# Will this change to a Trainium2 kernel pass its check?

The kernel runs 3 model parts in a row (whispd, granmoe, helium) on the 8 cores of one Trainium2 chip. It is written with Tile and Bass and kept as a source tree under src/, which a build step joins into one file. The check builds it, runs it in the instruction-level simulator with the race detector on, and compares the outputs with a reference. The source before the change passes.

## The change

~~~diff
--- a/src/common/stream.py
+++ b/src/common/stream.py
@@ -2,7 +2,7 @@
 from src.common import order
 from src.common.dt import nbytes
 RING = 16
-WINDOW = 900 * 1024
+WINDOW = 850_000
 class Load(NamedTuple):
     buf: str
     src: object
@@ -24,7 +24,6 @@
         self.k, self.loads, self.next, self.count = k, list(loads), 0, 0
         self.held = None
         self.sems = [k.tc.alloc_semaphore(f"load{i}") for i in range(RING)]
-        self.issued = []
     def advance(self):
         k = self.k
         while self.next < len(self.loads):
@@ -38,29 +37,24 @@
             if not k.arena.open(one.buf):
                 return
             first = self.next
-            self.next += 1
-            while self.next < len(self.loads) and self.joins(self.loads[first], self.loads[self.next]):
+            while self.next < len(self.loads) and getattr(self.loads[self.next], "buf", None) == one.buf:
                 self.next += 1
             self.issue(self.loads[first:self.next])
-    def joins(self, first, one):
-        return isinstance(one, Load) and one.buf == first.buf and max(first.size, one.size) < 180_000
     def issue(self, parts):
         k, sem = self.k, self.sems[self.count % RING]
         self.count += 1
-        tile, size = k[parts[0].buf], sum(one.size for one in parts)
-        room = self.room(size)
+        tile = k[parts[0].buf]
         with k.tc.tile_critical(name=f"load_{parts[0].buf}", done={(sem, 16 * len(parts)): [tile[:]]}) as section:
-            for one in parts:
+            for n, one in enumerate(parts):
+                self.wait_for_room(sem, parts[:n], one.size)
                 getattr(k.nc, one.queue).dma_start(out=tile[one.part], in_=one.src).then_inc(sem, 16)
-        for earlier in (room, self.held):
-            if earlier is not None:
-                order.after(k, section, earlier, "loads wait for room or for an exchange")
-        self.held = None
-        self.issued.append((size, tile[parts[-1].part]))
-    def room(self, size):
-        for before, place in reversed(self.issued):
-            size += before
+            self.wait_for_room(sem, parts, parts[-1].size)
+        if self.held is not None:
+            order.after(k, section, self.held, "loads wait for the exchange")
+            self.held = None
+    def wait_for_room(self, sem, issued, size):
+        for n in range(len(issued), 0, -1):
+            size += issued[n - 1].size
             if size > WINDOW:
-                sync = self.k.nc.sync
-                return sync.keepalive_nop([sync.lower_ap(place)])
+                return self.k.nc.sync.wait_ge(sem, 16 * n)
 
~~~

## Review

In src/common/stream.py the diff joins all successive loads of one buffer in one critical section and replaces the room nops by waits on the load semaphore inside it. This look reads the whole file before the change: how are the loads described, and how are the semaphores of the ring reused?

~~~text
$ cat -n src/common/stream.py | sed -n '1,70p'
1	from typing import NamedTuple
2	from src.common import order
3	from src.common.dt import nbytes
4	RING = 16
5	WINDOW = 900 * 1024
6	class Load(NamedTuple):
7	    buf: str
8	    src: object
9	    part: object = slice(None)
10	    queue: str = "sync"
11	    @property
12	    def size(self):
13	        return self.src.shape[0] * nbytes(self.src.shape, self.src.dtype)
14	class Gate(NamedTuple):
15	    mark: str
16	def pieces(one, count):
17	    n = one.src.shape[1] // count
18	    assert n * count == one.src.shape[1], one.buf
19	    for i in range(count):
20	        cut = (slice(None), slice(i * n, (i + 1) * n))
21	        yield one._replace(src=one.src[cut], part=cut)
22	class Stream:
23	    def __init__(self, k, loads):
24	        self.k, self.loads, self.next, self.count = k, list(loads), 0, 0
25	        self.held = None
26	        self.sems = [k.tc.alloc_semaphore(f"load{i}") for i in range(RING)]
27	        self.issued = []
28	    def advance(self):
29	        k = self.k
30	        while self.next < len(self.loads):
31	            one = self.loads[self.next]
32	            if isinstance(one, Gate):
33	                if one.mark not in k.marks:
34	                    return
35	                self.held = k.marks[one.mark]
36	                self.next += 1
37	                continue
38	            if not k.arena.open(one.buf):
39	                return
40	            first = self.next
41	            self.next += 1
42	            while self.next < len(self.loads) and self.joins(self.loads[first], self.loads[self.next]):
43	                self.next += 1
44	            self.issue(self.loads[first:self.next])
45	    def joins(self, first, one):
46	        return isinstance(one, Load) and one.buf == first.buf and max(first.size, one.size) < 180_000
47	    def issue(self, parts):
48	        k, sem = self.k, self.sems[self.count % RING]
49	        self.count += 1
50	        tile, size = k[parts[0].buf], sum(one.size for one in parts)
51	        room = self.room(size)
52	        with k.tc.tile_critical(name=f"load_{parts[0].buf}", done={(sem, 16 * len(parts)): [tile[:]]}) as section:
53	            for one in parts:
54	                getattr(k.nc, one.queue).dma_start(out=tile[one.part], in_=one.src).then_inc(sem, 16)
55	        for earlier in (room, self.held):
56	            if earlier is not None:
57	                order.after(k, section, earlier, "loads wait for room or for an exchange")
58	        self.held = None
59	        self.issued.append((size, tile[parts[-1].part]))
60	    def room(self, size):
61	        for before, place in reversed(self.issued):
62	            size += before
63	            if size > WINDOW:
64	                sync = self.k.nc.sync
65	                return sync.keepalive_nop([sync.lower_ap(place)])
~~~

The file showed that a Load has a queue field with the default sync, that sixteen semaphores rotate, and that only pieces smaller than 180,000 bytes shared one section before the change. Following Load, pieces and Stream from that file: where is each load built, in how many pieces, and on which queue?

~~~text
$ grep -rnE 'Load\(|pieces\(|Stream\(|Gate\(|\.advance\(|queue' src
src/schedule.py:29:    yield Gate("helium")
src/schedule.py:35:    k.stream = stream.Stream(k, loads(k))
src/schedule.py:122:        k.stream.advance()
src/schedule.py:147:    k.stream.advance()
src/common/ctx.py:13:        self.stream.advance()
src/common/stream.py:6:class Load(NamedTuple):
src/common/stream.py:10:    queue: str = "sync"
src/common/stream.py:14:class Gate(NamedTuple):
src/common/stream.py:16:def pieces(one, count):
src/common/stream.py:54:                getattr(k.nc, one.queue).dma_start(out=tile[one.part], in_=one.src).then_inc(sem, 16)
src/common/vectors.py:35:            yield Load(group.name + "_b", src[:].rearrange("(p c) -> p c", p=P), (slice(None), slice(at, at + v.tiles)))
src/common/vectors.py:37:            yield Load(group.name + "_b", src[:].rearrange("(r c) -> r c", c=P), slice(at, at + v.tiles))
src/common/vectors.py:39:            yield Load(group.name + "_b", src[:].rearrange("(r c) -> r c", r=1), slice(i, i + 1))
src/whispd/loads.py:9:    return Load(f"b{name}_row", k.ins[f"whispd_b_{name}"][:].rearrange("(r c) -> r c", r=1))
src/whispd/loads.py:12:    first = Load(f"w{name}A", w.rearrange("(g j) n -> j g n", j=COLS)[:128])
src/whispd/loads.py:14:    return first, [Load(f"w{name}B", third[h, 128:], slice(64 * h, 64 * h + 64)) for h in range(2)]
src/whispd/loads.py:19:    yield Load("x2", x[:2 * LOW, :].rearrange("(i t) d -> t i d", i=2), slice(0, LOW))
src/whispd/loads.py:20:    yield Load("x2", x[2 * LOW:, :].rearrange("(i t) d -> t i d", i=2), slice(LOW, HALF), "scalar")
src/whispd/loads.py:21:    yield from (one._replace(queue="scalar") for one in vectors.loads(k, inward))
src/whispd/loads.py:22:    yield Load("wq", wide(w["q"]))
src/whispd/loads.py:23:    yield Load("wk", wide(w["k"]))
src/whispd/loads.py:25:    yield Load("wv", wide(w["v"]))
src/whispd/loads.py:27:    yield from pieces(Load("mem0", mem[:, :3, :]), 3)
src/whispd/loads.py:28:    yield Load("wck", wide(w["ck"]))
src/whispd/loads.py:29:    yield from pieces(Load("mem1", mem[:, 3:, :]), 3)
src/whispd/loads.py:32:    yield from pieces(heads(k, "o")[0], 4)
src/whispd/loads.py:39:    yield Load("wcv", wide(k.ins["whispd_w_cv"]))
src/whispd/loads.py:40:    yield Load("wcq", rows(k.ins["whispd_w_cq"]))
src/whispd/loads.py:42:    yield from (*pieces(first, 4), *third)
src/whispd/loads.py:44:        yield from pieces(Load(f"w{n}", rows(k.ins[f"whispd_w_{n}"])), 6)
src/granmoe/loads.py:6:            yield Gate(part[1:-1])
src/granmoe/loads.py:9:        yield from pieces(Load("w" + part, src), 4)
src/granmoe/loads.py:11:    yield Load("gates", k.ins["granmoe_gates"][:, :])
src/helium/loads.py:4:        yield Load("trig", k.ins[f"helium_{n}"][:, :], slice(i, i + 1))
src/helium/loads.py:6:    yield from pieces(Load(f"{n}past", k.ins[f"helium_{n}_past"][:, 0, :, :].rearrange("b s e -> s b e")), 4)
src/helium/loads.py:9:        yield from pieces(Load(f"hw{n}", k.ins[f"helium_w_{n}"][:, :].rearrange("(k p) n -> p k n", p=128)), 4 if n in "qo" else 2)
~~~

The grep gave the builders: one queue for most loads, the scalar queue for the second x2 part and for the vectors of line 21. This look reads src/whispd/loads.py, to which the grep pointed: which tiles come in several pieces?

~~~text
$ cat -n src/whispd/loads.py | sed -n '1,46p'
1	from src.common import vectors
2	from src.common.stream import Load, pieces
3	from src.whispd.config import COLS, HALF, KT, LOW, VECTORS
4	def wide(w):
5	    return w[:, :].rearrange("(p c) n -> p c n", c=KT)
6	def rows(w):
7	    return w[:, :].rearrange("(k p) n -> p k n", p=128)
8	def row(k, name):
9	    return Load(f"b{name}_row", k.ins[f"whispd_b_{name}"][:].rearrange("(r c) -> r c", r=1))
10	def heads(k, name):
11	    w = k.ins[f"whispd_w_{name}"][:, :]
12	    first = Load(f"w{name}A", w.rearrange("(g j) n -> j g n", j=COLS)[:128])
13	    third = w.rearrange("(i h j) n -> h j i n", h=2, j=COLS)
14	    return first, [Load(f"w{name}B", third[h, 128:], slice(64 * h, 64 * h + 64)) for h in range(2)]
15	def loads(k):
16	    w = {n: k.ins[f"whispd_w_{n}"] for n in ("q", "k", "v", "ck")}
17	    x, mem = k.ins["whispd_x"], rows(k.ins["whispd_mem"])
18	    inward, qk, _ = VECTORS
19	    yield Load("x2", x[:2 * LOW, :].rearrange("(i t) d -> t i d", i=2), slice(0, LOW))
20	    yield Load("x2", x[2 * LOW:, :].rearrange("(i t) d -> t i d", i=2), slice(LOW, HALF), "scalar")
21	    yield from (one._replace(queue="scalar") for one in vectors.loads(k, inward))
22	    yield Load("wq", wide(w["q"]))
23	    yield Load("wk", wide(w["k"]))
24	    yield from vectors.loads(k, qk)
25	    yield Load("wv", wide(w["v"]))
26	    yield row(k, "v")
27	    yield from pieces(Load("mem0", mem[:, :3, :]), 3)
28	    yield Load("wck", wide(w["ck"]))
29	    yield from pieces(Load("mem1", mem[:, 3:, :]), 3)
30	    yield row(k, "cv")
31	    yield row(k, "o")
32	    yield from pieces(heads(k, "o")[0], 4)
33	def small(k):
34	    yield from vectors.loads(k, VECTORS[2])
35	    yield row(k, "co")
36	    yield row(k, "down")._replace(buf="x_2b", part=slice(HALF, HALF + 1))
37	def second(k):
38	    yield from heads(k, "o")[1]
39	    yield Load("wcv", wide(k.ins["whispd_w_cv"]))
40	    yield Load("wcq", rows(k.ins["whispd_w_cq"]))
41	    first, third = heads(k, "co")
42	    yield from (*pieces(first, 4), *third)
43	    for n in ("up", "down"):
44	        yield from pieces(Load(f"w{n}", rows(k.ins[f"whispd_w_{n}"])), 6)
~~~

The listing of src/common/stream.py showed that the size of a Load comes from nbytes, imported there from src/common/dt.py. Beside the loads, the byte count decides whether a wait is issued: where is nbytes defined, and which constants give the widths of the weights?

~~~text
$ grep -rnE 'def nbytes|return .*(size|prod)|^(COLS|LOW|HALF|P|DM|D|FF|H|E|HD|ROWS|[A-Z_]+) ?=|^[A-Z, ]+ = ' src
src/schedule.py:11:STAGES = ["w_in", "w_qkv", "w_self", "w_mix1", "w_out1", "w_cq", "w_cross", "w_mix2", "w_out2", "w_up", "w_down", "w_sum",
src/schedule.py:13:GROUPS = [*wconfig.VECTORS, *hconfig.VECTORS]
src/schedule.py:14:SHARDS = {**wconfig.SHARDS, **gconfig.SHARDS, **hconfig.SHARDS}
src/common/ids.py:8:HALF, ROW = range(2)
src/common/arena.py:3:LIMIT = 200 * 1024
src/common/arena.py:4:STEP = 64
src/common/banks.py:2:BANK = 2048
src/common/stream.py:4:RING = 16
src/common/stream.py:5:WINDOW = 900 * 1024
src/common/stream.py:46:        return isinstance(one, Load) and one.buf == first.buf and max(first.size, one.size) < 180_000
src/common/order.py:2:SYNC = mybir.DependencyInfo(mybir.DependencyClass.Sync, mybir.DependencyReason.DATA)
src/common/dt.py:4:ACT = mybir.ActivationFunctionType
src/common/dt.py:5:ALU = mybir.AluOpType
src/common/dt.py:6:X = mybir.AxisListType.X
src/common/dt.py:7:XY = mybir.AxisListType.XY
src/common/dt.py:8:CORES = 8
src/common/dt.py:9:GROUP = [list(range(CORES))]
src/common/dt.py:10:P = 128
src/common/dt.py:11:def nbytes(shape, dtype):
src/common/consts.py:3:EPS = (1e-05, 1e-06)
src/common/consts.py:4:MASKED = -1e30
src/common/vectors.py:11:        return -(-self.size // P)
src/common/vectors.py:25:        return (self.columns, P) if self.major == "c" else (len(self.vecs), self.vecs[0].size)
src/common/exchange.py:6:ARRIVED, SENT = range(2)
src/common/exchange.py:7:HALF_ENGINES = (0x000F, 0x0F00, 0x00F0, 0xF000)
src/common/norms.py:2:TABLES = "natural_log_exp_and_others"
src/whispd/cross_attn.py:6:PE_STEPS = "s00 s10 s01 s20 s11 w00 w01 w02 s21 w10 w11 w12 w20 w21 w22 m0 m1 m2"
src/whispd/cross_attn.py:7:ACT_STEPS = "x00 x01 x02 x10 x11 x12 x20 x21 x22"
src/whispd/cross_attn.py:8:DVE_STEPS = "v00 v10 v01 g0 v20 v11 g1 v21 g2 r0 d0 r1 d1 r2 d2"
src/whispd/cross_attn.py:9:SCORES = ["00", "10", "01", "20", "11", "21"]
src/whispd/config.py:3:T, D, S, HID = 192, 768, 1536, 3072
src/whispd/config.py:4:HALF = T // 2
src/whispd/config.py:5:LOW = 64
src/whispd/config.py:6:GROUPS, HEADS, E = 4, 3, 64
src/whispd/config.py:7:COLS = HEADS * E
src/whispd/config.py:8:KT = D // 128
src/whispd/config.py:9:LN_EPS = 1e-05
src/whispd/config.py:10:SCALE = 0.125
src/whispd/config.py:11:FF = HID // GROUPS
src/whispd/config.py:12:SHARDS = {
(80 lines in all)
~~~

The two looks gave D 768, HID 3072, GROUPS 4 and the six pieces of the up and down weights at src/whispd/loads.py 43-44, but not the body of nbytes nor the types. The grep pointed to SHARDS in src/whispd/config.py, line 12: which constants and shards give the shapes of the weights?

~~~text
$ cat -n src/whispd/config.py | sed -n '1,60p'
1	from src.common.ids import SPLIT2, SPLIT4
2	from src.common.vectors import Group, Vec
3	T, D, S, HID = 192, 768, 1536, 3072
4	HALF = T // 2
5	LOW = 64
6	GROUPS, HEADS, E = 4, 3, 64
7	COLS = HEADS * E
8	KT = D // 128
9	LN_EPS = 1e-05
10	SCALE = 0.125
11	FF = HID // GROUPS
12	SHARDS = {
13	    **{f"whispd_w_{n}": (None, SPLIT4) for n in ("q", "k", "v", "cq", "ck", "cv", "up")},
14	    **{f"whispd_b_{n}": (SPLIT4,) for n in ("q", "k", "v", "cq", "ck", "cv", "up")},
15	    "whispd_w_down": (SPLIT4, None),
16	    "whispd_mem": (SPLIT2, None),
17	}
18	VECTORS = [
19	    Group("vec_in", tuple(Vec(f"whispd_{n}", D) for n in ("g_a", "b_a"))),
20	    Group("vec_qk", tuple(Vec(f"whispd_b_{n}", COLS, "r") for n in ("q", "k", "ck", "cq"))),
21	    Group("vec_w", tuple(Vec(f"whispd_{n}", D, "c") for n in ("g_c", "b_c", "g_m", "b_m", "b_up"))),
22	]
~~~

The size property of Load rests on nbytes, which the grep placed at src/common/dt.py line 11. Beside the shapes, the body decides whether a size is that of one partition row or of the whole transfer: what does nbytes multiply?

~~~text
$ cat -n src/common/dt.py | sed -n '1,25p'
1	from concourse import mybir
2	F32 = mybir.dt.float32
3	BF16 = mybir.dt.bfloat16
4	ACT = mybir.ActivationFunctionType
5	ALU = mybir.AluOpType
6	X = mybir.AxisListType.X
7	XY = mybir.AxisListType.XY
8	CORES = 8
9	GROUP = [list(range(CORES))]
10	P = 128
11	def nbytes(shape, dtype):
12	    n = mybir.dt.size(dtype)
13	    for d in shape[1:]:
14	        n *= d
15	    return n
~~~

The grep over src also pointed to src/schedule.py, where line 35 builds the Stream and lines 122 and 147 advance it. In what order do the load lists follow each other?

~~~text
$ cat -n src/schedule.py | sed -n '1,60p'
1	from concourse.mybir import EngineType
2	from src.common import consts, ids, norms, stream, vectors, warm
3	from src.common.background import Background
4	from src.common.dt import ACT
5	from src.common.exchange import opened
6	from src.common.stream import Gate
7	from src.granmoe import config as gconfig, enter as genter, experts, loads as gloads, plan as gplan, result as gresult, select
8	from src.helium import attn, config as hconfig, enter as henter, loads as hloads, out as hout, past, plan as hplan, qkv as hqkv, rope
9	from src.whispd import config as wconfig, cross_attn, enter, ffn, loads as wloads, masks, memory, mix, plan, qkv, result, self_attn
10	from src.whispd.out_proj import Out
11	STAGES = ["w_in", "w_qkv", "w_self", "w_mix1", "w_out1", "w_cq", "w_cross", "w_mix2", "w_out2", "w_up", "w_down", "w_sum",
12	          "g_in", "g_exp", "g_mix", "h_in", "h_qkv", "h_attn", "h_mix", "h_out", "end"]
13	GROUPS = [*wconfig.VECTORS, *hconfig.VECTORS]
14	SHARDS = {**wconfig.SHARDS, **gconfig.SHARDS, **hconfig.SHARDS}
15	def bufs():
16	    small = [*consts.bufs("w_in", "end"), *ids.bufs("w_in", "end"), *vectors.bufs(GROUPS, "w_in", "h_in")]
17	    return [*small, *plan.BUFS, *gplan.BUFS, *hplan.BUFS]
18	def loads(k):
19	    yield from wloads.loads(k)
20	    yield from hloads.trig(k)
21	    yield from wloads.small(k)
22	    for group in hconfig.VECTORS:
23	        yield from vectors.loads(k, group)
24	    yield from gloads.gates(k)
25	    yield from wloads.second(k)
26	    yield from hloads.past(k, "k")
27	    yield from gloads.loads(k, "g0 u0 d0 g1 u1 d1 g2 u2 d2 g3 u3 d3")
28	    yield from hloads.weights(k, "kv")
29	    yield Gate("helium")
30	    yield from hloads.weights(k, "q")
31	    yield from hloads.past(k, "v")
32	    yield from hloads.weights(k, "o")
33	def setup(k):
34	    k.vec = vectors.Vectors(k, GROUPS)
35	    k.stream = stream.Stream(k, loads(k))
36	    consts.zeros(k)
37	    k.ids = ids.Ids(k.nc)
38	    k.stage("w_in")
39	    k.nc.scalar.preload_act_table_set(norms.TABLES)
40	    consts.make(k)
41	def self_setup(k):
42	    g = k.nc.gpsimd
43	    masks.run(k)
44	    k.vec.widen(wconfig.VECTORS[0])
45	    qkv.set_ones(k, k["v1"])
46	    g.memset(k["pT1"][:, :, 96:], 0.0)
47	def late_setup(k):
48	    g = k.nc.gpsimd
49	    qkv.set_ones(k, k["cv0"])
50	    consts.diagonal(k, "minus_ident", -1.0)
51	    ids.load(k)
52	def self_attention(k, bg):
53	    with opened(k, k["rx1"][:], stream="half", among_all=False) as x:
54	        k.stage("w_qkv")
55	        qkv.run(k, lambda: k.vec.widen(wconfig.VECTORS[1], 4))
56	        late_setup(k)
57	        k.stage("w_self")
58	        self_attn.run(k, bg)
59	        memory.value_bias(k, 2)
60	        k.stage("w_mix1")
~~~

Sizes count the whole transfer, and the up and down pieces are 128 x 768 elements, 196,608 bytes if two bytes each, so a fifth piece gives 983,040 against 850,000 and waits for 16 with four out. Open hazards: a wait that later pieces' increments can meet, reuse of a ring semaphore without a clear, a blocked sync engine, lost room across tiles. How do the docs treat semaphore waits on queued DMAs?

~~~text
$ grep -rnE '[Ss]emaphore race|same queue|in order|out of order|tile_critical|done=|wait_ge|ambigu' docs
(library or docs, not printed)
~~~

The docs grep pointed to docs/trainium-docs/programming-models/02-tile.md, lines 147 to 162: counts run from the section's entry and reach the body's own wait_ge, which bears on reuse of a ring semaphore. Beside it stand the rules for done=: does a wait for less than the listed count stand as valid, and what does the next section do at entry?

~~~text
$ cat -n docs/trainium-docs/programming-models/02-tile.md | sed -n '116,170p'
(library or docs, not printed)
~~~

The docs grep also showed that a DMA's full increment must arrive before its data counts as landed, and that earlier writes on a queue may end late. With four pieces out, 16 can be made of several pieces' increments. This grep asks the library: which rule of the race detector names a semaphore whose increments are not ordered with a wait?

~~~text
$ grep -rnE '[Ss]emaphore.{0,40}[Rr]ace|[Rr]ace.{0,40}[Ss]emaphore|unordered inc|concurrent.{0,30}increment|increments?.{0,60}(race|unordered|ambigu|different)|partial.{0,30}(wait|inc)' lib/concourse
(library or docs, not printed)
~~~

The docs lines closed ring reuse: the entry count is added to the body's own waits, and an increment waits for the previous section's count. They did not show a ban on a partial wait. The library grep gave no rule text but pointed to lib/concourse/race_detector.pyi, line 42: what does its stub say of a wait that several DMAs' increments can meet?

~~~text
$ cat -n lib/concourse/race_detector.pyi | sed -n '1,80p'
(library or docs, not printed)
~~~

The stub names the SemaphoreRace class but gives no rule for it. The earlier docs grep pointed to docs/trainium-docs/programming-models/01-bass.md, lines 194 to 284, with waits on one DMA semaphore at rising counts. Those waits have the form of the new wait_for_room: does the page allow a wait for 16 while more DMAs on that semaphore are under way?

~~~text
$ cat -n docs/trainium-docs/programming-models/01-bass.md | sed -n '184,262p'
(library or docs, not printed)
~~~

The lines read did not state whether a wait for 16 may stand while other DMAs on the semaphore are under way; the example there waits at counts that the kernel paces. That hazard stays open and weighs most. The question for the check is whether the detector rejects such a wait.

## Verdict

1. The change replaces the nops of room(), which held a section until an earlier tile part had landed, by wait_ge(sem, 16 * n) inside the section. It also joins pieces of 180,000 bytes or more, which had a section and a semaphore each.
2. Before, a wait on a ring semaphore came through done=, at the full count of its section. Now the body waits for part of that count.
3. In src/whispd/loads.py 43-44 the up and down weights come in six pieces. With KT 6 and FF 768, an up piece holds 128 x 768 elements, 196,608 bytes at a likely two bytes each. Ahead of the fifth, 5 x 196,608 = 983,040 exceeds 850,000, while 4 x 196,608 = 786,432 does not, so the wait is for 16 with four DMAs out, which can add 64. At four bytes each, a wait would likewise come with a later piece out.
4. The DMA page's grep lines say that a later descriptor's completion does not prove an earlier one's write. With four pieces out, increments of pieces two to four can meet the 16. This is the heaviest risk; the detector's rule was not read, so it is likely and not proved.
5. Ring reuse is closed by 02-tile.md 157: the entry count is added to the body's wait, and an increment waits for the previous section's count.
6. A deadlock is unlikely: the awaited DMAs are issued earlier in the same section. The blocked sync engine's other work was not read and stays open.

Forecast: semaphore race.

## The check

~~~text
tile_stack_whispd_granmoe_helium.py: 48 modules, 1563 lines
E   concourse.bass_interp.WorkerRaceCondition: Worker process crashed during simulation: 1 (exit code 1), 2 (exit code 1), 3 (exit code 1), 4 (exit code 1), 5 (exit code 1), 6 (exit code 1), 7 (exit code 1), 8 (exit code 1)
E   Worker 1 raised bass_rust.SemaphoreRace: SP (I-3354) waits for semaphore $113 load12 >= 16, which can be met by SP (I-183) (incremented it to 16) and also by SP (I-186) (incremented it to 64): on hardware the wait may pass after either.
E   (The other workers' errors are in this exception's `raised`, and on stderr.)
1 failed
~~~

## Finding the cause

The check answered the open question: the detector rejects the wait of SP I-3354 for load12 >= 16, which I-183 at 16 and I-186 at 64 can meet. That message does not name the tile. From its names, do further lines of check.log tell the tile, and are other semaphores hit?

~~~text
$ grep -rnE 'SemaphoreRace|load12|I-3354|I-18[3-8]\b|stream.py' check.log
29:bass_rust.SemaphoreRace: SP (I-3354) waits for semaphore $113 load12 >= 16, which can be met by SP (I-183) (incremented it to 16) and also by SP (I-186) (incremented it to 64): on hardware the wait may pass after either.
43:bass_rust.SemaphoreRace: SP (I-3354) waits for semaphore $113 load12 >= 16, which can be met by SP (I-183) (incremented it to 16) and also by SP (I-186) (incremented it to 64): on hardware the wait may pass after either.
57:bass_rust.SemaphoreRace: SP (I-3354) waits for semaphore $113 load12 >= 16, which can be met by SP (I-183) (incremented it to 16) and also by SP (I-186) (incremented it to 64): on hardware the wait may pass after either.
71:bass_rust.SemaphoreRace: SP (I-3354) waits for semaphore $113 load12 >= 16, which can be met by SP (I-183) (incremented it to 16) and also by SP (I-186) (incremented it to 64): on hardware the wait may pass after either.
85:bass_rust.SemaphoreRace: SP (I-3354) waits for semaphore $113 load12 >= 16, which can be met by SP (I-183) (incremented it to 16) and also by SP (I-186) (incremented it to 64): on hardware the wait may pass after either.
99:bass_rust.SemaphoreRace: SP (I-3354) waits for semaphore $113 load12 >= 16, which can be met by SP (I-183) (incremented it to 16) and also by SP (I-186) (incremented it to 64): on hardware the wait may pass after either.
113:bass_rust.SemaphoreRace: SP (I-3354) waits for semaphore $113 load12 >= 16, which can be met by SP (I-183) (incremented it to 16) and also by SP (I-186) (incremented it to 64): on hardware the wait may pass after either.
127:bass_rust.SemaphoreRace: SP (I-3354) waits for semaphore $113 load12 >= 16, which can be met by SP (I-183) (incremented it to 16) and also by SP (I-186) (incremented it to 64): on hardware the wait may pass after either.
142:E   Worker 1 raised bass_rust.SemaphoreRace: SP (I-3354) waits for semaphore $113 load12 >= 16, which can be met by SP (I-183) (incremented it to 16) and also by SP (I-186) (incremented it to 64): on hardware the wait may pass after either.
~~~

The diff gives the body of the changed Stream, while the printed file was the version before it. Beside the log, the cure needs the exact lines now in src/common/stream.py: where do the two calls of wait_for_room stand, and what do they pass?

~~~text
$ cat -n src/common/stream.py | sed -n '22,62p'
22	class Stream:
23	    def __init__(self, k, loads):
24	        self.k, self.loads, self.next, self.count = k, list(loads), 0, 0
25	        self.held = None
26	        self.sems = [k.tc.alloc_semaphore(f"load{i}") for i in range(RING)]
27	    def advance(self):
28	        k = self.k
29	        while self.next < len(self.loads):
30	            one = self.loads[self.next]
31	            if isinstance(one, Gate):
32	                if one.mark not in k.marks:
33	                    return
34	                self.held = k.marks[one.mark]
35	                self.next += 1
36	                continue
37	            if not k.arena.open(one.buf):
38	                return
39	            first = self.next
40	            while self.next < len(self.loads) and getattr(self.loads[self.next], "buf", None) == one.buf:
41	                self.next += 1
42	            self.issue(self.loads[first:self.next])
43	    def issue(self, parts):
44	        k, sem = self.k, self.sems[self.count % RING]
45	        self.count += 1
46	        tile = k[parts[0].buf]
47	        with k.tc.tile_critical(name=f"load_{parts[0].buf}", done={(sem, 16 * len(parts)): [tile[:]]}) as section:
48	            for n, one in enumerate(parts):
49	                self.wait_for_room(sem, parts[:n], one.size)
50	                getattr(k.nc, one.queue).dma_start(out=tile[one.part], in_=one.src).then_inc(sem, 16)
51	            self.wait_for_room(sem, parts, parts[-1].size)
52	        if self.held is not None:
53	            order.after(k, section, self.held, "loads wait for the exchange")
54	            self.held = None
55	    def wait_for_room(self, sem, issued, size):
56	        for n in range(len(issued), 0, -1):
57	            size += issued[n - 1].size
58	            if size > WINDOW:
59	                return self.k.nc.sync.wait_ge(sem, 16 * n)
~~~

The load order was shown in src/schedule.py, where line 27 loads the granmoe weights, and the grep pointed to src/granmoe/loads.py, lines 6 to 11. Beside the up and down weights, which other tiles come in several pieces, and so can meet a wait inside their section?

~~~text
$ cat -n src/granmoe/loads.py | sed -n '1,12p'
1	from src.common.stream import Gate, Load, pieces
2	def loads(k, parts):
3	    names = {"g": "gate", "u": "up", "d": "down"}
4	    for part in parts.split():
5	        if part[0] == "[":
6	            yield Gate(part[1:-1])
7	            continue
8	        src = k.ins[f"granmoe_w_{names[part[0]]}"][int(part[1]), :, :].rearrange("(k p) f -> p k f", p=128)
9	        yield from pieces(Load("w" + part, src), 4)
10	def gates(k):
11	    yield Load("gates", k.ins["granmoe_gates"][:, :])
~~~

The log lines named one wait and its two increments in all eight workers, not the tile. The file shows waits for 16 * n with n below the issued count, and the granmoe weights come in four pieces. The question now is whether a wait for every DMA issued so far, with a count of those already awaited, clears the race.

The message names SP I-3354, waiting for load12 >= 16, and two increments of that semaphore: I-183, counted to 16, and I-186, counted to 64. So four DMAs are out while the wait asks for one. The changed wait_for_room, src/common/stream.py 55-59, walks back from the last piece and waits for 16 * n, where n can be lower than len(issued). Line 51 calls it after all pieces. load12 is likely the section of the first four-piece out weight: at a likely two bytes, four pieces of 196,608 plus one more make 983,040, over 850,000 only at n = 1. By the message the wait may pass after either increment, so it does not show which piece has landed. The added line `return self.k.nc.sync.wait_ge(sem, 16 * n)` set it off.

~~~diff
--- a/src/common/stream.py
+++ b/src/common/stream.py
@@ -43,18 +43,18 @@
     def issue(self, parts):
         k, sem = self.k, self.sems[self.count % RING]
         self.count += 1
-        tile = k[parts[0].buf]
+        tile, landed = k[parts[0].buf], 0
         with k.tc.tile_critical(name=f"load_{parts[0].buf}", done={(sem, 16 * len(parts)): [tile[:]]}) as section:
             for n, one in enumerate(parts):
-                self.wait_for_room(sem, parts[:n], one.size)
+                landed = self.wait_for_room(sem, parts[:n], landed, one.size)
                 getattr(k.nc, one.queue).dma_start(out=tile[one.part], in_=one.src).then_inc(sem, 16)
-            self.wait_for_room(sem, parts, parts[-1].size)
+            self.wait_for_room(sem, parts, landed, parts[-1].size)
         if self.held is not None:
             order.after(k, section, self.held, "loads wait for the exchange")
             self.held = None
-    def wait_for_room(self, sem, issued, size):
-        for n in range(len(issued), 0, -1):
-            size += issued[n - 1].size
-            if size > WINDOW:
-                return self.k.nc.sync.wait_ge(sem, 16 * n)
+    def wait_for_room(self, sem, issued, landed, size):
+        if len(issued) > landed and size + sum(one.size for one in issued[landed:]) > WINDOW:
+            self.k.nc.sync.wait_ge(sem, 16 * len(issued))
+            return len(issued)
+        return landed
 
~~~

The build likely succeeds and the kernel passes: each wait on a load semaphore then asks for the full sum of the increments issued before it, which no smaller set of DMAs can reach. Whether the longer waits on SP hold up other work in a cycle was not read and remains the risk.

~~~text
tile_stack_whispd_granmoe_helium.py: 48 modules, 1563 lines
Relative error of output 0 in the simulator: 4.915e-03
Relative error of output 1 in the simulator: 5.109e-03
Relative error of output 2 in the simulator: 6.053e-03
1 passed
~~~

The fix was run again with one part left out at a time (lines of the changed kernel):
- src/common/stream.py:46: needed; without it: E   UnboundLocalError: cannot access local variable 'landed' where it is not associated with a value
- src/common/stream.py:49: needed; without it: E   TypeError: common_stream__Stream.wait_for_room() missing 1 required positional argument: 'size'
- src/common/stream.py:51: needed; without it: E   TypeError: common_stream__Stream.wait_for_room() missing 1 required positional argument: 'size'
- src/common/stream.py:55: needed; without it: E   TypeError: common_stream__Stream.wait_for_room() takes 4 positional arguments but 5 were given

## Why

In src/common/stream.py the changed wait_for_room puts wait_ge(sem, 16 * n) into a load section, where n can be lower than the number of DMAs already issued on that semaphore. The check stopped with SemaphoreRace: SP I-3354 waits for load12 >= 16, which I-183, counted to 16, and I-186, counted to 64, can both meet. The message names no tile; by the load order it is likely woA, in four pieces. The patch that waits for 16 * len(issued) passed; it also leaves pieces already awaited out of the sum, and the runs do not separate the two.

In these runs a wait for 16 with four DMAs counted on load12 failed, while waits for the full count of a section's DMAs issued so far, or listed in done=, held.

Read before the verdict: src/common/stream.py:1-70, src/whispd/loads.py:1-46, src/whispd/config.py:1-60, src/common/dt.py:1-25, src/schedule.py:1-60, docs/trainium-docs/programming-models/02-tile.md:116-170, lib/concourse/race_detector.pyi:1-80, docs/trainium-docs/programming-models/01-bass.md:184-262.
